# Will this change to a Trainium2 kernel pass its check?

The kernel runs 3 model parts in a row (unet, mamba780, pythia1b) on the 8 cores of one Trainium2 chip. It is written with Tile and Bass and kept as a source tree under src/, which a build step joins into one file. The check builds it, runs it in the instruction-level simulator with the race detector on, and compares the outputs with a reference. The source before the change passes.

## The change

~~~diff
--- a/src/schedule.py
+++ b/src/schedule.py
@@ -25,11 +25,13 @@
     conv.block1(k)
     load.late_dmas(k)
     after_gather(k, 0, k.act)
+    stream.issue_by(k.act, k.sem("w.c"), unet.taps(k, 2, TAPS[2:])[0])
     prep.dmas(k)
     warm(k, 27, k.ps[7])
     conv.convolve1(k)
-    after_gather(k, 0, k.sp)
-    stream.issue(k, unet.L_C2, unet.taps(k, 2, TAPS) + q[:1])
+    after_gather(k, 0, k.sp, k.pool)
+    stream.issue_by(k.pool, k.sem("w.qkv"), pythia.attention(k, "v"))
+    stream.issue(k, unet.L_C2, unet.taps(k, 2, TAPS[:2]) + q[:1])
     conv.block2(k)
     after_sends(k, 1, k.sp, k.act)
     stream.issue(k, unet.L_K, key[:1] + q[1:] + key[1:])
@@ -42,7 +44,7 @@
     conv.block3(k)
     after_gather(k, 2, k.sp)
     first, later = mamba.loads(k)
-    stream.issue(k, mamba.L_U, first + pythia.early(k) + later)
+    stream.issue(k, mamba.L_U, first + pythia.early(k) + later + mamba.output_loads(k))
     after_gather(k, 2, k.pool)
     stream.issue_by(k.pool, k.sem("w.dt"), mamba.dt_loads(k))
     prep.columns(k, k.ps[7])
@@ -60,7 +62,7 @@
     p_prep.keys(k, range(3, 6), (k.ps[0], k.ps[1]), k.ps[7])
 def mamba_stream(k, y0):
     after_gather(k, 4, k.sp)
-    stream.issue(k, mamba.L_O, mamba.output_loads(k) + pythia.values(k) + pythia.up(k, 0) + pythia.up(k, 1))
+    stream.issue(k, pythia.L_VP, pythia.values(k) + pythia.up(k, 0) + pythia.up(k, 1))
     output.own_rows(k, y0)
 def mamba_layer(k, y0):
     b = k.ps
@@ -95,7 +97,7 @@
     k.pool.wait_ge(k.sem("mj.pe"), 6)
     rows.residual(k)
     output.send_rows(k, y0)
-    stream.issue_by(k.pool, k.sem("w.qkv"), pythia.attention(k, "kv"))
+    stream.issue_by(k.pool, k.sem("w.qkv"), pythia.attention(k, "k"))
     rows.repeat(k)
     k.pe.wait_ge(k.sem("mf.ac"), 16)
     ssd.link(k, b[7])
--- a/src/unet/conv.py
+++ b/src/unet/conv.py
@@ -5,6 +5,8 @@
 from src.unet.config import B1, B2, BA, CHUNKS, CUT, G1, G2, GA, POS, S1, S2, TAPS, ZERO
 from src.unet import load
 from src.unet.plan import L_C1, L_C2
+def ready(k, first, third):
+    return [loaded(k, first), loaded(k, first + 1), (k.sem("w.c"), third)]
 def convolve(k, c, w, ready, g, wide, fold, between=None):
     pe, cv = k.pe, k.sem("un.cv")
     def taps(chunks, a, b, begin, end):
@@ -54,8 +56,7 @@
     activate(k, 0, wide, fold, ACT.Silu)
     send(k, 0, "gA")
 def convolve1(k):
-    ready = [loaded(k, L_C1), loaded(k, L_C1 + 1), (k.sem("w.c1"), 48)]
-    convolve(k, 0, k.sb["wc1"], ready, k.sb["gA"], k.ps[4], k.ps[5], load.vectors)
+    convolve(k, 0, k.sb["wc1"], ready(k, L_C1, 48), k.sb["gA"], k.ps[4], k.ps[5], load.vectors)
 def block2(k):
     vec, v, cv = k.sb["vec"], k.dve, k.sem("un.cv")
     wide, fold = k.ps[4][:], k.ps[5][:, 0:128]
@@ -67,7 +68,7 @@
     activate(k, 1, wide, fold, ACT.Silu)
     send(k, 1, "gB")
 def convolve2(k):
-    convolve(k, 1, k.sb["wc2"], [loaded(k, L_C2 + n) for n in range(3)], k.sb["gB"], k.ps[2], k.ps[3])
+    convolve(k, 1, k.sb["wc2"], ready(k, L_C2, 96), k.sb["gB"], k.ps[2], k.ps[3])
 def block3(k):
     s, vec, v, cv, dv = k.sb, k.sb["vec"], k.dve, k.sem("un.cv"), k.sem("un.res")
     v.wait_ge(k.sem("un.h"), 2)
--- a/src/unet/load.py
+++ b/src/unet/load.py
@@ -17,7 +17,7 @@
     for i, name in enumerate(VECTORS[:2]):
         k.act.dma_start(out=s["vrow"][i : i + 1, :], in_=ins[f"unet_{name}"].unsqueeze(0)).then_inc(k.sem("in.v1"), 16)
     load_table(k, SILU)
-    issue_by(k.act, k.sem("w.c1"), taps(k, 1, TAPS[2:])[0])
+    issue_by(k.act, k.sem("w.c"), taps(k, 1, TAPS[2:])[0])
     k.act.wait_ge(k.sem("in.g"), 16)
     k.act.copy(s["groups"][:], s["groups_f"][:]).then_inc(k.sem("in.grp"), 1)
 def late_dmas(k):
--- a/src/unet/plan.py
+++ b/src/unet/plan.py
@@ -54,8 +54,8 @@
     ("ptc", (P, 4, 512), BF, "MA", 12288),
     ("yT", (P, CHUNKS, 384), BF, "YT", 0),
 ]
-L_C1, L_C2, L_Q, L_K, L_QS, L_KS = 0, 2, 5, 6, 7, 8
-LOADS = 9
+L_C1, L_C2, L_Q, L_K, L_QS, L_KS = 0, 2, 4, 5, 6, 7
+LOADS = 8
 def _rows(dst, src):
     by = src.rearrange("(r q) n -> r q n", q=160)
     return [(dst[:, 0:8], src.rearrange("(r q) n -> q r n", q=160)[0:128])] + [(dst[:, 8 + h], by[:, 128 + h : 160 : 2]) for h in range(2)]
~~~

## Review

The change moves weight loads between queues and renumbers load slots. In what order does src/schedule.py place the loads and the work around them?

~~~text
$ cat -n src/schedule.py | sed -n '1,80p'
1	from concourse import mybir
2	from src.common import arena, stream
3	from src.common.exchange import GAIN, PIECES, arrival, on_rank0_wait, sends_done
4	from src.common.kernel import BF
5	from src.common.warm import warm
6	from src.common.tables import EXP, GELU, SILU, SQRT, load_table
7	from src.mamba import conv as m_conv, decay, gate, norm, output as m_output, plan as mamba, prep, proj, rows, ssd
8	from src.pythia import attention as p_attention, ffn, norm as p_norm, output as p_output, plan as pythia, prep as p_prep, qkv as p_qkv
9	from src.unet import attention, conv, load, output, plan as unet
10	from src.unet.config import TAPS
11	def after_sends(k, n, *engs):
12	    for eng in engs:
13	        eng.wait_ge(k.sem(f"agl{n}"), PIECES)
14	def after_gather(k, n, *engs):
15	    for eng in engs:
16	        eng.wait_ge(arrival(k, n, "B"), 16 * (n // 2 + 1))
17	def unet_layer(k):
18	    load.dmas(k)
19	    stream.issue(k, unet.L_C1, unet.taps(k, 1, TAPS[:2]))
20	    q, key = unet.query_key(k, "q"), unet.query_key(k, "k")
21	    load.turn(k)
22	    prep.columns_begin(k)
23	    rows.squares_begin(k)
24	    prep.masks(k)
25	    conv.block1(k)
26	    load.late_dmas(k)
27	    after_gather(k, 0, k.act)
28	    prep.dmas(k)
29	    warm(k, 27, k.ps[7])
30	    conv.convolve1(k)
31	    after_gather(k, 0, k.sp)
32	    stream.issue(k, unet.L_C2, unet.taps(k, 2, TAPS) + q[:1])
33	    conv.block2(k)
34	    after_sends(k, 1, k.sp, k.act)
35	    stream.issue(k, unet.L_K, key[:1] + q[1:] + key[1:])
36	    stream.issue_by(k.act, k.sem("w.v"), unet.value(k))
37	    stream.issue_by(k.act, k.sem("w.o"), unet.out(k))
38	    warm(k, 25, k.ps[0])
39	    conv.convolve2(k)
40	    after_sends(k, 1, k.pool)
41	    stream.issue_by(k.pool, k.sem("w.qkv"), pythia.attention(k, "q"))
42	    conv.block3(k)
43	    after_gather(k, 2, k.sp)
44	    first, later = mamba.loads(k)
45	    stream.issue(k, mamba.L_U, first + pythia.early(k) + later)
46	    after_gather(k, 2, k.pool)
47	    stream.issue_by(k.pool, k.sem("w.dt"), mamba.dt_loads(k))
48	    prep.columns(k, k.ps[7])
49	    prep.diagonals(k)
50	    warm(k, 24, k.ps[5])
51	    attention.run(k, p_prep.dmas)
52	    conv.send(k, 3, "gB")
53	    k.pe.wait_ge(k.sem("un.h"), 8)
54	    p_prep.keys(k, range(0, 3), (k.ps[4], k.ps[5]), k.ps[7])
55	    prep.gains(k)
56	    warm(k, 3, k.ps[7])
57	    output.project(k)
58	    prep.late_gains(k)
59	    p_prep.columns(k, k.ps[6])
60	    p_prep.keys(k, range(3, 6), (k.ps[0], k.ps[1]), k.ps[7])
61	def mamba_stream(k, y0):
62	    after_gather(k, 4, k.sp)
63	    stream.issue(k, mamba.L_O, mamba.output_loads(k) + pythia.values(k) + pythia.up(k, 0) + pythia.up(k, 1))
64	    output.own_rows(k, y0)
65	def mamba_layer(k, y0):
66	    b = k.ps
67	    k.pe.wait_ge(k.sem("pk.ac"), 6)
68	    norm.squares(k)
69	    output.turn_rows(k, b[5])
70	    def aside(k):
71	        proj.dt(k, b[0])
72	        norm.sums(k, b[7])
73	    proj.first(k, (b[3], b[1], b[2]), aside)
74	    decay.steps(k, b[0])
75	    norm.spread(k, b[6])
76	    decay.cumulate(k, b[0])
77	    decay.fades(k, 0, b[7], "mn.dv", 1)
78	    decay.fades(k, 1, b[0], "md.dv", 8)
79	    decay.fades(k, 2, b[6], "mn.dv", 2)
80	    m_conv.pad(k)
~~~

How do stream.issue and stream.issue_by choose the queue and the semaphore, and how does a load's slot number enter?

~~~text
$ cat -n src/common/stream.py | sed -n '1,16p'
1	RING = 8
2	TURN = 48
3	def ring(k, i):
4	    return k.sem(f"w{i % RING}")
5	def loaded(k, i):
6	    return ring(k, i), TURN * (i // RING + 1)
7	def issue(k, first, loads):
8	    for i, parts in enumerate(loads, first):
9	        assert len(parts) == 3
10	        if i >= RING:
11	            k.sp.wait_ge(ring(k, i), TURN * (i // RING))
12	        for dst, src in parts:
13	            k.sp.dma_start(out=dst, in_=src).then_inc(ring(k, i), 16)
14	def issue_by(eng, sem, parts):
15	    for dst, src in parts:
16	        eng.dma_start(out=dst, in_=src).then_inc(sem, 16)
~~~

stream.issue sends through k.sp, one ring semaphore of 8 per load with a wait from load 8 on; issue_by counts 16 per part on a given semaphore. The hazards so far are ring renumbering, w.c and w.qkv counts, and memory taken earlier. Where does unet/plan.py place the tiles?

~~~text
$ cat -n src/unet/plan.py | sed -n '1,74p'
1	from concourse import bass
2	from src.common.kernel import BF, F32, P
3	from src.unet.config import CHUNKS, MINE, POS
4	PLAN = [
5	    ("eye", (P, 128), F32, "CONST", 0),
6	    ("groups", (P, 512), BF, "CONST", 512),
7	    ("groups_f", (P, 512), F32, "UA", 14944),
8	    ("eye_bf", (P, 128), BF, "CONST", 2560),
9	    ("ones_bf", (P, 128), BF, "CONST", 2816),
10	    ("wc1", (P, CHUNKS, 3, MINE), BF, "UW", 0),
11	    ("wc2", (P, CHUNKS, 3, MINE), BF, "UW", 9600),
12	    ("wq", (P, CHUNKS, 192), BF, "UW", 19200),
13	    ("wk", (P, CHUNKS, 192), BF, "UW", 23040),
14	    ("wv", (P, CHUNKS, MINE), BF, "UW", 26880),
15	    ("wo", (P, CHUNKS, MINE), BF, "UW", 30080),
16	    ("gA", (P, CHUNKS, POS), BF, "UG", 0),
17	    ("gB", (P, CHUNKS, POS), BF, "UG", 10240),
18	    ("xt", (P, 4, MINE), BF, "UA", 0),
19	    ("x0", (P, 512), BF, "UA", 1280),
20	    ("x1", (P, 128), BF, "UA", 2304),
21	    ("xn0", (P, 512), F32, "UA", 2560),
22	    ("xn1", (P, 128), F32, "UA", 4608),
23	    ("h0", (P, 512), BF, "UA", 5120),
24	    ("h1", (P, 128), BF, "UA", 6144),
25	    ("vrow", (16, MINE), BF, "UA", 6400),
26	    ("vrow4", (16, 128), BF, "UA", 6720),
27	    ("vec", (P, 11, 2), F32, "UA", 6976),
28	    ("gn_st", (P, 12), F32, "UA", 7072),
29	    ("gn_mv", (P, 4), F32, "UA", 7136),
30	    ("gn_gm", (P, 4), F32, "UA", 7168),
31	    ("gn_hi", (P, 4), BF, "CONST", 1536),
32	    ("gn_lo", (P, 4), BF, "CONST", 1568),
33	    ("gn_ms", (P, 2), F32, "CONST", 1600),
34	    ("gn_sc", (P, 2), F32, "UA", 7200),
35	    ("gn_bi", (P, 2), F32, "UA", 7232),
36	    ("brow", (4, 128), BF, "UA", 7264),
37	    ("brv", (1, MINE), BF, "UA", 7520),
38	    ("bcol", (P, 4), F32, "UA", 7840),
39	    ("bvb", (P, MINE), F32, "UA", 7872),
40	    ("q0", (P, 512), BF, "UA", 8512),
41	    ("k0", (P, 512), BF, "UA", 9536),
42	    ("qs", (P, 256), BF, "UA", 10560),
43	    ("ks", (P, 512), BF, "UA", 11072),
44	    ("v0", (P, 4, MINE), BF, "UA", 12096),
45	    ("negm", (P, 3, 4), BF, "UA", 13376),
46	    ("mrow", (P, 512), BF, "UA", 13408),
47	    ("mrowc", (P, 256), BF, "UA", 14432),
48	    ("rec0", (P, 512), F32, "UA", 14944),
49	    ("rec1", (P, 128), F32, "UA", 16992),
50	    ("inv64", (P, 128), BF, "CONST", 3072),
51	    ("warm", (P, 512), BF, "MA", 26496),
52	    ("neghalf", (P, 128), F32, "CONST", 3456),
53	    ("pt", (P, 2, 4, 512), BF, "UG", 0),
54	    ("ptc", (P, 4, 512), BF, "MA", 12288),
55	    ("yT", (P, CHUNKS, 384), BF, "YT", 0),
56	]
57	L_C1, L_C2, L_Q, L_K, L_QS, L_KS = 0, 2, 5, 6, 7, 8
58	LOADS = 9
59	def _rows(dst, src):
60	    by = src.rearrange("(r q) n -> r q n", q=160)
61	    return [(dst[:, 0:8], src.rearrange("(r q) n -> q r n", q=160)[0:128])] + [(dst[:, 8 + h], by[:, 128 + h : 160 : 2]) for h in range(2)]
62	def taps(k, c, js):
63	    return [_rows(k.sb[f"wc{c}"][:, :, j], k.ins[f"unet_w_c{c}"][j]) for j in js]
64	def query_key(k, x):
65	    dst, src, odd = k.sb[f"w{x}"], k.ins[f"unet_w_{x}"], k.rank(k.sp) % 2
66	    return [_rows(dst[:, :, 0:128], src[:, bass.ds(odd * 192, 128)]), _rows(dst[:, :, 128:192], src[:, 128:192])]
67	def value(k):
68	    dst, src, odd = k.sb["wv"], k.ins["unet_w_v"], k.rank(k.act) % 2
69	    return _rows(dst[:, :, 0:128], src[:, bass.ds(odd * 192, 128)]) + _rows(dst[:, :, 128:160], src[:, bass.ds(odd * 32 + 128, 32)])
70	def out(k):
71	    src, wo = k.ins["unet_w_o"], k.sb["wo"]
72	    by = src.rearrange("(k q) n -> q k n", q=320)
73	    last = src.rearrange("(k q) n -> k q n", q=320)[:, 128:192].rearrange("k (x h) n -> k x (h n)", h=2)
74	    return [(wo[:, 0:8:2], by[0:128]), (wo[:, 1:8:2], by[192:320]), (wo[:, 8:10].rearrange("p h n -> p (h n)"), last)]
~~~

The ring formula in stream.py is known; the load numbers of the second layer are not yet. Which numbers do mamba.L_U and L_O get, what do loads and output_loads write, and where are those tiles?

~~~text
$ cat -n src/mamba/plan.py | sed -n '1,66p'
1	from concourse import bass
2	from src.common.arena import pack
3	from src.common.kernel import BF, F32, P
4	from src.mamba.config import BC, CH, CHUNKS, EXTRA, HEADS, LAST, MINE, ROWS, U, WIDTH
5	from src.unet.plan import LOADS as UNET_LOADS
6	KC = CHUNKS + EXTRA
7	PLAN = pack("CONST", 4096, [("tri", (P, 128), F32), ("ones_f", (P, 128), F32), ("mask4", (P, 512), BF), ("mask_f", (P, 512), F32)])
8	PLAN += pack("MW", 0, [("wub", (P, KC, WIDTH), BF), ("wz", (P, KC, MINE), BF), ("wdt", (P, KC, HEADS), BF)])
9	PLAN += pack("CONST", 1632, [("tri_bf", (P, 128), BF), ("dah", (P, 18), BF), ("dal", (P, 18), BF), ("gT24", (P, 3, 32), BF)])
10	PLAN += pack("MO", 0, [("wor", (P, 3, CH), BF)])
11	PLAN += pack("UG", 0, [("rx", (ROWS, 3, CH), BF), ("r24", (96, 2, CH), BF), ("link", (P, 384), BF), ("put2", (P, 2, 128), BF), ("pb", (P, 2, CH), BF),
12	                       ("ssg24", (LAST, 8), F32), ("ssr", (96, 8, 3), F32)])
13	PLAN += pack("UG", 9216, [("yb", (P, 3, 512), BF)])
14	PLAN += pack("UG", 15360, [("p24", (96, 512), BF)])
15	PLAN += pack("MA", 7680, [("rb", (P, 3, CH), BF)])
16	PLAN += pack("UA", 6400, [
17	    ("E", (P, 18, 128), BF), ("vald", (P, 3, MINE), BF), ("vald2", (P, 2, MINE), BF), ("S1", (P, MINE), BF), ("S2", (P, MINE), BF),
18	    ("ysum", (P, 2, MINE), F32)])
19	PLAN += pack("UA", 19456, [("wcol", (P, 10), BF), ("pick", (P, 80), BF)])
20	PLAN += pack("UA", 2560, [("xrow", (LAST, CH), BF), ("xres", (P, 12, LAST), BF)])
21	PLAN += pack("MA", 0, [("sq", (P, CHUNKS, 384), BF)])
22	PLAN += pack("MA", 0, [("sz", (P, 3, MINE), BF), ("mg", (P, 3, MINE), BF), ("gT", (P, 3, 384), BF), ("sqj", (P, MINE), BF)])
23	PLAN += pack("MA", 7680, [("Rb", (P, 384), F32), ("uS", (P, 5, 392), BF), ("valT", (P, 3, 384), BF), ("putT", (P, 384), BF), ("getT", (P, 384), BF)])
24	PLAN += pack("MA", 16992, [
25	    ("dg", (P, 20, 128), BF), ("dskip", (P, 3, 128), BF), ("mvrow", (17, 128), BF), ("trow", (4, 640), BF), ("brow3", (1, 18), BF),
26	    ("gcol", (P, 17), F32), ("tapc", (P, 20), F32), ("b18", (P, 18), F32), ("skc", (P, 3), F32), ("rst", (P, 3), F32),
27	    ("dx", (P, 18), F32), ("dl", (P, 18), F32), ("dt", (P, 18), F32), ("da", (P, 18), F32), ("na", (P, 6), F32), ("nrl", (P, 18), F32),
28	    ("tot", (P, 18), F32), ("er", (P, 18), F32), ("de", (P, 18), F32), ("et", (P, 18), F32), ("ssq", (P, 3), F32),
29	    ("rs", (96, 3), F32), ("rs24", (24, 1), F32), ("pickx", (P, 80), F32),
30	    ("f2", (P, 12), F32), ("f3", (P, 6), F32)])
31	PLAN += pack("UG", 12288, [("pb2", (P, CH), BF)])
32	PLAN += pack("MA", 16992, [("rxs", (96, 3, 512), BF), ("vald3", (P, MINE), BF)])
33	FIRST = UNET_LOADS
34	L_U, L_UX, L_BC, L_BCX, L_KP, L_Z, L_ZX, L_O = range(FIRST, FIRST + 8)
35	LOADS = FIRST + 8
36	def _rows(dst, src):
37	    by = src.rearrange("(r q) n -> r q n", q=160)
38	    return [(dst[:, 0:8], src.rearrange("(r q) n -> q r n", q=160)[0:128])] + [(dst[:, 8 + h], by[:, 128 + h : 160 : 2]) for h in range(2)]
39	def _extra(dst, src):
40	    last = src[1408:1440].rearrange("(c h) n -> c h n", h=2)
41	    return [(dst[:, 10], src[1280:1408]), (dst[0:96, 11], src[1440:1536]), (dst[0:16, 12:14], last)]
42	def loads(k):
43	    wub, w = k.sb["wub"], {x: k.ins[f"mamba780_w_{x}"] for x in "zu"}
44	    mine = w["u"][:, bass.ds(k.rank(k.sp) * MINE, MINE)]
45	    out = []
46	    for dst, src in ((wub[:, :, U:BC], mine), (wub[:, :, BC:WIDTH], w["u"][:, 3072:3328]), (k.sb["wz"], w["z"])):
47	        out += [_rows(dst, src[0:1280]), _extra(dst, src)]
48	    return out[:4], out[4:]
49	def dt_loads(k):
50	    dst, src = k.sb["wdt"], k.ins["mamba780_w_dt"]
51	    return _rows(dst, src[0:1280]) + _extra(dst, src)
52	def output_loads(k):
53	    by = k.ins["mamba780_w_o"].rearrange("(m p) n -> p m n", p=128)
54	    return [[(k.sb["wor"][:, m], by[:, m]) for m in range(3)]]
55	def vectors(k):
56	    s, ins = k.sb, {x: k.ins[f"mamba780_{x}"] for x in ("g_a", "taps", "dt_bias", "a_log", "skip", "g_o")}
57	    g, r = ins["g_a"], s["mvrow"]
58	    by = g[0:1280].rearrange("(r q) -> r q", q=160)
59	    out = [(r[0:8, :], by[:, 0:128], False)]
60	    out += [(r[8 + h : 9 + h, :].rearrange("o (r c) -> o r c", r=8), by[:, 128 + h : 160 : 2].unsqueeze(0), True) for h in range(2)]
61	    out += [(r[10:11, :], g[1280:1408].unsqueeze(0), False), (r[11:12, 0:96], g[1440:1536].unsqueeze(0), False)]
62	    out += [(r[12 + h : 13 + h, 0:16], g[1408 + h : 1440 : 2].unsqueeze(0), True) for h in range(2)]
63	    out += [(r[14:17, :], ins["g_o"].rearrange("(m p) -> m p", p=128), False)]
64	    mine = ins["taps"][:, bass.ds(k.rank(k.act) * MINE, MINE)]
65	    out += [(s["trow"][:, 0:384], mine, False), (s["trow"][:, 384:640], ins["taps"][:, 3072:3328], False)]
66	    return out + [(s["brow3"][:, 6 * i : 6 * i + 6], ins[x].unsqueeze(0), False) for i, x in enumerate(("dt_bias", "a_log", "skip"))]
~~~

The change uses pythia.L_VP and splits pythia.attention into k and v. Is L_VP defined, what does attention return for one letter, and where do the pythia tiles lie?

~~~text
$ cat -n src/pythia/plan.py | sed -n '1,40p'
1	from src.common.arena import pack
2	from src.common.kernel import BF, F32, P
3	from src.mamba.plan import L_KP, LOADS as MAMBA_LOADS
4	from src.pythia.config import CHUNKS, HEAD, NROWS, OWN, TOK, UP
5	PLAN = pack("PK", 0, [("kT", (P, 2, TOK, 128), BF), ("pwq", (P, CHUNKS, HEAD), BF), ("pwk", (P, CHUNKS, HEAD), BF), ("pwv", (P, CHUNKS, HEAD), BF),
6	                      ("vp", (P, TOK, HEAD), BF)])
7	PLAN += pack("MA", 0, [("kp", (P, TOK, HEAD), BF)])
8	PLAN += pack("UW", 0, [("wup", (P, CHUNKS, 128 * UP), BF)])
9	PLAN += [("wdown", (P, UP, 2048), BF, "MW", 0), ("pwo", (P, 2, 2048), BF, "MW", 32768)]
10	PLAN += pack("SPARE", 3584, [("prow", (NROWS, 128), BF), ("pcol", (P, NROWS), F32), ("rot", (64, 64), BF)])
11	PLAN += pack("UA", 1280, [("y2row", (TOK, 2048), BF)])
12	PLAN += pack("UA", 6400, [
13	    ("xT", (P, CHUNKS, TOK), BF), ("ha", (P, CHUNKS, TOK), BF), ("hm", (P, CHUNKS, TOK), BF), ("pgain", (P, 4, CHUNKS, TOK), BF), ("pt1", (P, CHUNKS, TOK), BF),
14	    ("xf", (P, OWN, TOK), F32), ("xsq", (P, OWN, TOK), BF), ("xh", (P, OWN, TOK), BF), ("rsb", (P, TOK), F32), ("lnm", (P, TOK), F32), ("lnr", (P, TOK), F32),
15	    ("dgs", (TOK, TOK), F32), ("qk", (P, 2, 2, TOK), BF), ("vT", (P, 2, TOK), F32), ("prod", (P, 2, TOK), F32), ("sS", (P, TOK), F32),
16	    ("pe1", (TOK, 130), BF), ("pT", (P, TOK), BF), ("dg2", (TOK, 2, TOK), F32), ("rp", (P, 2, TOK), F32), ("mixT", (P, 2, TOK), BF),
17	    ("upb", (P, UP, TOK), F32), ("hid", (P, UP, TOK), BF), ("eye8", (P, 128), BF)])
18	PLAN += pack("MA", 0, [("rv", (P, 8, 2 * TOK), F32), ("po", (P, CHUNKS, TOK), F32), ("ysl", (P, 2, TOK), F32),
19	                          ("y2s", (TOK, HEAD), BF), ("smx", (TOK, 4), F32)])
20	L_VP, L_UP0, L_UP1, L_PO, L_DN0, L_DN1 = range(MAMBA_LOADS, MAMBA_LOADS + 6)
21	def _thirds(dst, src, cuts):
22	    return [(dst[:, a:b], src[:, a:b]) for a, b in zip(cuts, cuts[1:])]
23	def _rows(x):
24	    return x.rearrange("(k p) n -> p k n", p=128)
25	def early(k):
26	    past = k.ins["pythia1b_k_past"].rearrange("b o s e -> s (b o) e")
27	    return [_thirds(k.sb["kp"], past, (0, 8, 16, 24))]
28	def attention(k, names):
29	    return [(k.sb[f"pw{x}"][:], _rows(k.ins[f"pythia1b_w_{x}"])) for x in names]
30	def values(k):
31	    return [_thirds(k.sb["vp"], k.ins["pythia1b_v_past"].rearrange("b o s e -> s (b o) e"), (0, 8, 16, 24))]
32	def up(k, half):
33	    cuts = (0, 3, 6, 8) if half == 0 else (8, 11, 14, 16)
34	    return [_thirds(k.sb["wup"], _rows(k.ins["pythia1b_w_up"]), cuts)]
35	def down(k, half):
36	    cuts = (0, 2, 3, 4) if half == 0 else (4, 6, 7, 8)
37	    return [_thirds(k.sb["wdown"], _rows(k.ins["pythia1b_w_down"]), cuts)]
38	def out(k):
39	    o, w = _rows(k.ins["pythia1b_w_o"]), k.sb["pwo"]
40	    return [[(w[:, 0], o[:, 0]), (w[:, 1, 0:1024], o[:, 1, 0:1024]), (w[:, 1, 1024:2048], o[:, 1, 1024:2048])]]
~~~

wor alone lies in region MO and pwv has its own bytes in PK. L_VP follows mamba.LOADS, so load numbers stay consistent: 8 to 15 for the second layer, 16 on for the third. Which lines of src/ increment or wait on w.c and w.qkv, and which use a load number?

~~~text
$ grep -rnE 'w\.c|w\.qkv|w\.dt|w\.v|w\.o|loaded\(|L_[A-Z]|LOADS' src
src/mamba/output.py:7:from src.mamba.plan import L_O
src/mamba/output.py:29:    pe.wait_ge(*loaded(k, L_O))
src/mamba/plan.py:5:from src.unet.plan import LOADS as UNET_LOADS
src/mamba/plan.py:33:FIRST = UNET_LOADS
src/mamba/plan.py:34:L_U, L_UX, L_BC, L_BCX, L_KP, L_Z, L_ZX, L_O = range(FIRST, FIRST + 8)
src/mamba/plan.py:35:LOADS = FIRST + 8
src/mamba/prep.py:6:from src.mamba.plan import L_BC, L_BCX, L_U, L_UX, L_Z, L_ZX, vectors
src/mamba/prep.py:69:    for eng, loads in ((k.dve, (L_U, L_UX, L_BC, L_BCX)), (k.act, (L_Z, L_ZX))):
src/mamba/prep.py:71:            eng.wait_ge(*loaded(k, i))
src/mamba/prep.py:79:    v.wait_ge(k.sem("w.dt"), 16 * 6)
src/pythia/output.py:6:from src.pythia.plan import L_DN0, L_DN1, L_PO
src/pythia/output.py:16:    pe.wait_ge(ring(k, L_PO), TURN * (L_PO // RING + 1))
src/pythia/output.py:21:    for load in (L_DN0, L_DN1):
src/pythia/plan.py:3:from src.mamba.plan import L_KP, LOADS as MAMBA_LOADS
src/pythia/plan.py:20:L_VP, L_UP0, L_UP1, L_PO, L_DN0, L_DN1 = range(MAMBA_LOADS, MAMBA_LOADS + 6)
src/pythia/attention.py:4:from src.pythia.plan import L_VP
src/pythia/attention.py:50:    pe.wait_ge(ring(k, L_VP), TURN * (L_VP // RING + 1))
src/pythia/ffn.py:4:from src.pythia.plan import L_UP0, L_UP1
src/pythia/ffn.py:8:    for load in (L_UP0, L_UP1):
src/pythia/qkv.py:8:    pe.wait_ge(k.sem("w.qkv"), 16 * 3)
src/pythia/prep.py:5:from src.pythia.plan import L_KP
src/pythia/prep.py:32:    pe.wait_ge(ring(k, L_KP), TURN * (L_KP // RING + 1))
src/schedule.py:19:    stream.issue(k, unet.L_C1, unet.taps(k, 1, TAPS[:2]))
src/schedule.py:32:    stream.issue(k, unet.L_C2, unet.taps(k, 2, TAPS) + q[:1])
src/schedule.py:35:    stream.issue(k, unet.L_K, key[:1] + q[1:] + key[1:])
src/schedule.py:36:    stream.issue_by(k.act, k.sem("w.v"), unet.value(k))
src/schedule.py:37:    stream.issue_by(k.act, k.sem("w.o"), unet.out(k))
src/schedule.py:41:    stream.issue_by(k.pool, k.sem("w.qkv"), pythia.attention(k, "q"))
src/schedule.py:45:    stream.issue(k, mamba.L_U, first + pythia.early(k) + later)
src/schedule.py:47:    stream.issue_by(k.pool, k.sem("w.dt"), mamba.dt_loads(k))
src/schedule.py:63:    stream.issue(k, mamba.L_O, mamba.output_loads(k) + pythia.values(k) + pythia.up(k, 0) + pythia.up(k, 1))
src/schedule.py:98:    stream.issue_by(k.pool, k.sem("w.qkv"), pythia.attention(k, "kv"))
src/schedule.py:151:    stream.issue(k, pythia.L_PO, pythia.out(k) + pythia.down(k, 0) + pythia.down(k, 1))
src/schedule.py:229:        k.sp.wait_ge(*stream.loaded(k, pythia.L_DN1))
src/common/stream.py:5:def loaded(k, i):
src/unet/output.py:8:    k.pe.wait_ge(k.sem("w.o"), 16 * 3)
src/unet/plan.py:57:L_C1, L_C2, L_Q, L_K, L_QS, L_KS = 0, 2, 5, 6, 7, 8
src/unet/plan.py:58:LOADS = 9
src/unet/conv.py:7:from src.unet.plan import L_C1, L_C2
src/unet/conv.py:57:    ready = [loaded(k, L_C1), loaded(k, L_C1 + 1), (k.sem("w.c1"), 48)]
(48 lines in all)
~~~

w.c now counts two groups of three parts on k.act with waits at 48 and 96. The grep gave src/unet/conv.py line 57 as the line where (w.c1, 48) enters ready. Which lines of this file show the engines that wait for the third tap, and the order of k.act work around the sends?

~~~text
$ cat -n src/unet/conv.py | sed -n '1,80p'
1	from src.common.exchange import PIECES, arrival, gather160
2	from src.common.groupnorm import DVE_STEPS, combine, moments, moments_both
3	from src.common.kernel import ACT, ALU, BF
4	from src.common.stream import loaded
5	from src.unet.config import B1, B2, BA, CHUNKS, CUT, G1, G2, GA, POS, S1, S2, TAPS, ZERO
6	from src.unet import load
7	from src.unet.plan import L_C1, L_C2
8	def convolve(k, c, w, ready, g, wide, fold, between=None):
9	    pe, cv = k.pe, k.sem("un.cv")
10	    def taps(chunks, a, b, begin, end):
11	        for n, j in enumerate(TAPS):
12	            lo, hi = max(a, 1 - j), min(b, POS + 1 - j)
13	            pe.wait_ge(*ready[n])
14	            for ch in chunks:
15	                mm = pe.matmul(wide[:, lo:hi], w[:, ch, j, 0:128], g[:, ch, lo + j - 1 : hi + j - 1], start=(begin and n + ch == 0),
16	                               stop=(end and n == 2 and ch == 7), skip_group_check=True)
17	        return mm
18	    pe.wait_ge(arrival(k, c, "A"), 16)
19	    taps(range(8), 0, CUT - 1, True, False)
20	    pe.wait_ge(arrival(k, c, "F"), 32)
21	    taps((8, 9), 0, POS, False, False)
22	    pe.wait_ge(arrival(k, c, "B"), 16)
23	    taps(range(8), CUT - 1, POS, False, True).then_inc(cv, 1)
24	    if between:
25	        between(k)
26	    for n, j in enumerate(TAPS):
27	        for ch in range(CHUNKS):
28	            for q in range(4):
29	                lo, hi = max(128 * q, 1 - j), min(128 * q + 128, POS + 1 - j)
30	                mm = pe.matmul(fold[32 * q : 32 * q + 32, lo - 128 * q : hi - 128 * q], w[:, ch, j, 128:160], g[:, ch, lo + j - 1 : hi + j - 1],
31	                               start=(n + ch == 0), stop=(n == 2 and ch == CHUNKS - 1), tile_position=(0, 32 * q))
32	    mm.then_inc(cv, 1)
33	def activate(k, n, src0, src1, func):
34	    s, a, h = k.sb, k.act, k.sem("un.h")
35	    if n:
36	        a.wait_ge(k.sem(f"agl{n - 1}"), PIECES)
37	    a.wait_ge(k.sem("gn.dv"), DVE_STEPS * n + 19)
38	    a.activation(s["h0"][:], src0, func, bias=s["gn_bi"][:, 0:1], scale=s["gn_sc"][:, 0:1]).then_inc(h, 1)
39	    a.wait_ge(k.sem("gn.dv"), DVE_STEPS * n + 20)
40	    a.activation(s["h1"][:], src1, func, bias=s["gn_bi"][:, 1:2], scale=s["gn_sc"][:, 1:2]).then_inc(h, 1)
41	def send(k, n, buf):
42	    gather160(k, n, k.sb[buf], k.sb["h0"][:], k.sb["h1"], CUT, k.sem("un.h"), 2 * n + 2)
43	def block1(k):
44	    s, vec, v, a = k.sb, k.sb["vec"], k.dve, k.act
45	    wide, fold = k.ps[0][:].bitcast(BF)[:, 0:512], k.ps[1][:].bitcast(BF)[:, 0:128]
46	    v.wait_ge(k.sem("in.pe"), 1)
47	    k.pe.wait_ge(k.sem("in.grp"), 1)
48	    moments_both(k, 0, wide, fold)
49	    load.first_vectors(k)
50	    combine(k, 0, vec[:, G1], vec[:, B1], vec[:, ZERO])
51	    a.wait_ge(k.sem("gn.dv"), 2)
52	    a.copy(s["x0"][:], wide)
53	    a.copy(s["x1"][:], fold)
54	    activate(k, 0, wide, fold, ACT.Silu)
55	    send(k, 0, "gA")
56	def convolve1(k):
57	    ready = [loaded(k, L_C1), loaded(k, L_C1 + 1), (k.sem("w.c1"), 48)]
58	    convolve(k, 0, k.sb["wc1"], ready, k.sb["gA"], k.ps[4], k.ps[5], load.vectors)
59	def block2(k):
60	    vec, v, cv = k.sb["vec"], k.dve, k.sem("un.cv")
61	    wide, fold = k.ps[4][:], k.ps[5][:, 0:128]
62	    v.wait_ge(k.sem("in.dv"), 9)
63	    for a, src in enumerate((wide, fold)):
64	        v.wait_ge(cv, 1 + a)
65	        moments(k, 1, a, src, vec[:, S1])
66	    combine(k, 1, vec[:, G2], vec[:, B2], vec[:, S1])
67	    activate(k, 1, wide, fold, ACT.Silu)
68	    send(k, 1, "gB")
69	def convolve2(k):
70	    convolve(k, 1, k.sb["wc2"], [loaded(k, L_C2 + n) for n in range(3)], k.sb["gB"], k.ps[2], k.ps[3])
71	def block3(k):
72	    s, vec, v, cv, dv = k.sb, k.sb["vec"], k.dve, k.sem("un.cv"), k.sem("un.res")
73	    v.wait_ge(k.sem("un.h"), 2)
74	    for a, (out, bank, x) in enumerate((("xn0", k.ps[2][:], "x0"), ("xn1", k.ps[3][:, 0:128], "x1"))):
75	        v.wait_ge(cv, 3 + a)
76	        v.scalar_tensor_tensor(s[out][:], bank, vec[:, S2, a : a + 1], s[x][:], ALU.add, ALU.add).then_inc(dv, 1)
77	        v.wait_ge(dv, 1 + a)
78	        moments(k, 2, a, s[out][:], vec[:, ZERO])
79	    combine(k, 2, vec[:, GA], vec[:, BA], vec[:, ZERO])
80	    activate(k, 2, s["xn0"][:], s["xn1"][:], ACT.Identity)
~~~

The change renames the semaphore of the k.act load in src/unet/load.py. What stands on k.act and k.pool before and after that load, and does anything there wait for it?

~~~text
$ cat -n src/unet/load.py | sed -n '1,80p'
1	from concourse import bass
2	from src.common.kernel import ALU, BF
3	from src.common.stream import issue_by
4	from src.common.turn import columns, turn as turn_blocks
5	from src.common.tables import SILU, load_table
6	from src.common.consts import first_table
7	from src.unet.config import S1, TAPS, TIME, VECTORS, ZERO
8	from src.unet.plan import taps
9	NV = len(VECTORS)
10	def dmas(k):
11	    s, ins, ld = k.sb, k.ins, k.sem("in.x")
12	    table = k.nc.inline_tensor(first_table(), name="first_table")
13	    k.act.dma_start(out=s["eye"][:], in_=table[:, 0:128]).then_inc(ld, 16)
14	    k.pool.remote_dma_hostgen_rebase()
15	    k.sp.dma_start(out=s["xt"][:], in_=ins["unet_x"].rearrange("(i p) c -> p i c", p=128)).then_inc(ld, 16)
16	    k.sp.dma_start(out=s["groups_f"][:], in_=table[:, 128:640]).then_inc(k.sem("in.g"), 16)
17	    for i, name in enumerate(VECTORS[:2]):
18	        k.act.dma_start(out=s["vrow"][i : i + 1, :], in_=ins[f"unet_{name}"].unsqueeze(0)).then_inc(k.sem("in.v1"), 16)
19	    load_table(k, SILU)
20	    issue_by(k.act, k.sem("w.c1"), taps(k, 1, TAPS[2:])[0])
21	    k.act.wait_ge(k.sem("in.g"), 16)
22	    k.act.copy(s["groups"][:], s["groups_f"][:]).then_inc(k.sem("in.grp"), 1)
23	def late_dmas(k):
24	    s, ins, lv = k.sb, k.ins, k.sem("in.v")
25	    for i, name in enumerate(VECTORS[2:], 2):
26	        row = ins[f"unet_{name}"]
27	        row = row if name == "time" else row.unsqueeze(0)
28	        k.act.dma_start(out=s["vrow"][i : i + 1, :], in_=row).then_inc(lv, 16)
29	    odd = k.rank(k.act) % 2
30	    for i, x in enumerate("qk"):
31	        row = ins[f"unet_b_{x}"].unsqueeze(0)
32	        k.act.dma_start(out=s["brow"][2 * i : 2 * i + 1, :], in_=row[:, bass.ds(odd * 192, 128)]).then_inc(lv, 16)
33	        for half in (0, 64):
34	            k.act.dma_start(out=s["brow"][2 * i + 1 : 2 * i + 2, half : half + 64], in_=row[:, 128:192]).then_inc(lv, 16)
35	    row = ins["unet_b_v"].unsqueeze(0)
36	    k.act.dma_start(out=s["brv"][:, 0:128], in_=row[:, bass.ds(odd * 192, 128)]).then_inc(lv, 16)
37	    k.act.dma_start(out=s["brv"][:, 128:160], in_=row[:, bass.ds(odd * 32 + 128, 32)]).then_inc(lv, 16)
38	def four(k, n):
39	    src = k.sb["vrow"][0:n, 128:160].unsqueeze(1).to_broadcast([n, 4, 32])
40	    return k.dve.tensor_copy(k.sb["vrow4"][0:n].rearrange("p (j c) -> p j c", j=4), src)
41	def turn(k):
42	    s, v, pe = k.sb, k.dve, k.pe
43	    ld, dv, tp = k.sem("in.x"), k.sem("in.dv"), k.sem("in.pe")
44	    v.memset(s["ones_bf"][:], 1.0)
45	    v.memset(s["inv64"][:], 1.0 / 64)
46	    v.memset(s["neghalf"][:], -0.5)
47	    v.memset(s["warm"][:], 0.0)
48	    v.memset(s["vec"][:, ZERO, :], 0.0)
49	    v.wait_ge(ld, 32)
50	    v.tensor_copy(s["eye_bf"][:], s["eye"][:]).then_inc(dv, 1)
51	    wide, fold, eye = k.ps[0][:].bitcast(BF), k.ps[1][:].bitcast(BF), s["eye_bf"]
52	    pe.wait_ge(dv, 1)
53	    turn_blocks(k, [(dst, s["xt"][:, i, 0:128]) for i, dst in enumerate(columns(wide, 4))])
54	    for i in range(4):
55	        mm = pe.transpose(fold[32 * i : 32 * i + 32, 0:128], s["xt"][:, i, 128:160], eye[:], tile_position=(0, 32 * i))
56	    mm.then_inc(tp, 1)
57	def first_vectors(k):
58	    s, v, pe, dv, tp = k.sb, k.dve, k.pe, k.sem("in.dv"), k.sem("in.pe")
59	    cols = k.ps[2][:].bitcast(BF)
60	    v.wait_ge(k.sem("in.v1"), 32)
61	    four(k, 2).then_inc(dv, 1)
62	    pe.wait_ge(dv, 2)
63	    turn_blocks(k, [(cols[:, 0:2], s["vrow"][0:2, 0:128]), (cols[:, 16:18], s["vrow4"][0:2])]).then_inc(tp, 1)
64	    v.wait_ge(tp, 2)
65	    for tile in range(2):
66	        v.tensor_copy(s["vec"][:, 0:2, tile], cols[:, 16 * tile : 16 * tile + 2]).then_inc(dv, 1)
67	def vectors(k):
68	    s, v, pe, dv, tp = k.sb, k.dve, k.pe, k.sem("in.dv"), k.sem("in.pe")
69	    cols = k.ps[2][:].bitcast(BF)
70	    v.wait_ge(k.sem("in.v"), 16 * (NV - 2 + 8))
71	    four(k, NV).then_inc(dv, 1)
72	    pe.wait_ge(dv, 5)
73	    turn_blocks(k, [(cols[:, 0:NV], s["vrow"][0:NV, 0:128]), (cols[:, 16 : 16 + NV], s["vrow4"][0:NV]), (cols[:, 32:36], s["brow"][:])])
74	    pe.matmul(k.ps[3][:, 0:160], s["ones_bf"][0:1, :], s["brv"][:]).then_inc(tp, 1)
75	    v.wait_ge(tp, 3)
76	    for tile in range(2):
77	        v.tensor_copy(s["vec"][:, 2:NV, tile], cols[:, 16 * tile + 2 : 16 * tile + NV]).then_inc(dv, 1)
78	    v.tensor_copy(s["bcol"][:], cols[:, 32:36])
79	    v.tensor_copy(s["bvb"][:], k.ps[3][:, 0:160]).then_inc(dv, 1)
80	    v.wait_ge(dv, 8)
~~~

Two groups of DMA increments on w.c with no k.act wait on w.c between them pose a question of queue order. Which pages say how DMA completion, queues and semaphores work?

~~~text
$ grep -rnE '[Ss]emaphore.*(race|order|DMA|queue)|queue.*(order|FIFO|complet)|in order' docs
(library or docs, not printed)
~~~

Page engines/05-dma-engines.md, lines 131 to 156, treats queue ordering and two DMAs in flight on one semaphore. Does one queue guarantee that the first group on w.c completes first?

~~~text
$ cat -n docs/trainium-docs/engines/05-dma-engines.md | sed -n '129,155p'
(library or docs, not printed)
~~~

Line 152 of the DMA page says a partial count with two DMAs in flight can be met by the later DMA's engines. Which semaphores of src/ get DMA increments in steps of 16 and which waits use less than the sum?

~~~text
$ grep -rnE 'dma_start|wait_ge\(.*(16|32|48|64|TURN)' src
src/mamba/output.py:47:    pe.wait_ge(k.sem("mg.r24"), 64)
src/mamba/output.py:53:    v.wait_ge(k.sem("mg.r24"), 64)
src/mamba/rows.py:12:    k.pool.wait_ge(k.sem("mr.x"), 16)
src/mamba/rows.py:31:    v.wait_ge(k.sem("mr.s"), 48)
src/mamba/rows.py:53:    k.pool.wait_ge(k.sem("mr.s"), 48)
src/mamba/rows.py:75:        k.act.dma_start(out=dst, in_=src).then_inc(k.sem(f"mo.own{j}"), 16)
src/mamba/rows.py:78:    k.pool.wait_ge(k.sem(f"mo.own{j}"), 48)
src/mamba/prep.py:17:        k.act.dma_start(out=dst, in_=src, allow_slow_non_contiguous=slow).then_inc(ld, 16)
src/mamba/prep.py:18:    k.act.dma_start(out=k.sb["tri"][:], in_=table[:, :]).then_inc(ld, 16)
src/mamba/prep.py:19:    k.act.dma_start(out=k.sb["pickx"][:], in_=pick[:, :]).then_inc(ld, 16)
src/mamba/prep.py:29:    pe.wait_ge(k.sem("mp.ld"), 16 * (NVEC + 2))
src/mamba/prep.py:79:    v.wait_ge(k.sem("w.dt"), 16 * 6)
src/pythia/output.py:16:    pe.wait_ge(ring(k, L_PO), TURN * (L_PO // RING + 1))
src/pythia/output.py:22:        pe.wait_ge(ring(k, load), TURN * (load // RING + 1))
src/pythia/output.py:37:    v.wait_ge(k.sem("po.r"), 16)
src/pythia/attention.py:50:    pe.wait_ge(ring(k, L_VP), TURN * (L_VP // RING + 1))
src/pythia/ffn.py:9:        pe.wait_ge(ring(k, load), TURN * (load // RING + 1))
src/pythia/qkv.py:8:    pe.wait_ge(k.sem("w.qkv"), 16 * 3)
src/pythia/prep.py:11:        k.act.dma_start(out=s["prow"][at : at + n, :], in_=ins[f"pythia1b_{name}"].rearrange("(k p) -> k p", p=128)).then_inc(ld, 16)
src/pythia/prep.py:15:            k.act.dma_start(out=s["prow"][row : row + 1, half : half + ROT], in_=ins[f"pythia1b_{name}"]).then_inc(ld, 16)
src/pythia/prep.py:19:    pe.wait_ge(k.sem("pp.ld"), 16 * NVEC)
src/pythia/prep.py:32:    pe.wait_ge(ring(k, L_KP), TURN * (L_KP // RING + 1))
src/schedule.py:16:        eng.wait_ge(arrival(k, n, "B"), 16 * (n // 2 + 1))
src/schedule.py:100:    k.pe.wait_ge(k.sem("mf.ac"), 16)
src/schedule.py:150:    k.sp.wait_ge(k.sem("mg.r24"), 64)
src/schedule.py:206:    k.pool.wait_ge(k.sem("po.y"), 16)
src/schedule.py:209:    k.pool.wait_ge(k.sem("mg.l"), 16 * 10)
src/schedule.py:210:    k.pool.wait_ge(k.sem("mr.l"), 16 * 3)
src/schedule.py:214:        k.nc.sync.dma_start(out=out, in_=dram)
src/schedule.py:235:        k.nc.sync.dma_start(out=k.outs[2], in_=k.sb["y2row"][:])
src/common/stream.py:11:            k.sp.wait_ge(ring(k, i), TURN * (i // RING))
src/common/stream.py:13:            k.sp.dma_start(out=dst, in_=src).then_inc(ring(k, i), 16)
src/common/stream.py:16:        eng.dma_start(out=dst, in_=src).then_inc(sem, 16)
src/unet/output.py:8:    k.pe.wait_ge(k.sem("w.o"), 16 * 3)
src/unet/output.py:28:    k.sp.dma_start(out=rows_view(dram)[:, :, 0:MINE], in_=k.sb["xt"][:]).then_inc(k.sem("un.own"), 16)
src/unet/conv.py:18:    pe.wait_ge(arrival(k, c, "A"), 16)
src/unet/conv.py:20:    pe.wait_ge(arrival(k, c, "F"), 32)
src/unet/conv.py:22:    pe.wait_ge(arrival(k, c, "B"), 16)
src/unet/load.py:13:    k.act.dma_start(out=s["eye"][:], in_=table[:, 0:128]).then_inc(ld, 16)
src/unet/load.py:15:    k.sp.dma_start(out=s["xt"][:], in_=ins["unet_x"].rearrange("(i p) c -> p i c", p=128)).then_inc(ld, 16)
(52 lines in all)
~~~

On the ring, line 11 in stream.py waits for the earlier load first; for gather arrivals, schedule.py line 16 asks for 16 at gather 0 and 32 at gather 2. The w.c hazard stays open on the order side: k.act issues its second group of 48 with no wait for the first 48.

## Verdict

1. The change lets k.act load the third tap of wc1 and of wc2 on one semaphore, w.c (48 each), loads pwv and wor earlier, and drops one ring load.
2. Ring: L_Q to L_KS become 4 to 7, L_U to L_O 8 to 15, L_VP onward 16 to 21. The issue lists follow these numbers, and stream.py line 11 makes k.sp wait for load i-8 before it issues load i. Closed.
3. Memory: wor is the single tile of MO; pwv has its own bytes in PK (pythia/plan.py line 5); wc2 keeps its place at UW 9600. Closed.
4. w.qkv: v, q and k still give 48, and qkv.py line 8 waits for 48. Closed.
5. w.c: formerly w.c1 had one group, and its wait for 48 was the whole sum. Now convolve1 on k.pe waits for 48, while k.act issues the second group after gather 0. Nothing makes k.act wait for the first 48 or for the k.pe wait in convolve1 before it issues the second group. The DMA page, line 152, says that a later DMA's early engines can fill such a count. A semaphore race is the likely outcome.

Forecast: semaphore race.

## The check

~~~text
tile_stack_unet_mamba780_pythia1b.py: 39 modules, 1897 lines
E   concourse.bass_interp.WorkerRaceCondition: Worker process crashed during simulation: 1 (exit code 1), 3 (exit code 1), 4 (exit code 1), 5 (exit code 1), 6 (exit code 1), 7 (exit code 1)
E   Worker 1 raised bass_rust.SemaphoreRace: PE (I-452) waits for semaphore $104 w_c >= 48, which can be met by Activation (I-267) (incremented it to 16), Activation (I-268) (incremented it to 32), Activation (I-269) (incremented it to 48) and also by Activation (I-386) (incremented it to 64), Activation (I-387) (incremented it to 80), Activation (I-388) (incremented it to 96): on hardware the wait may pass after either.
E   (The other workers' errors are in this exception's `raised`, and on stderr.)
1 failed
~~~

## Finding the cause

The check answered the open question: worker 1 reports that the k.pe wait for w_c at 48 can be met by either k.act group, the hazard of step 5. Now the question is whether one semaphore per load group clears the report and leaves no other.

The message names PE instruction I-452 waiting for w_c at 48, with increments to 16, 32 and 48 by I-267 to I-269 and to 64, 80 and 96 by I-386 to I-388, all from Activation. The first three are the third tap of wc1, issued in src/unet/load.py line 20; the last three are the third tap of wc2, issued in src/schedule.py after after_gather(k, 0, k.act). No k.act wait on w.c stands between them, and the wait in convolve1 on k.pe is not ordered before the second group. Parts of both groups can therefore make up 48 before the wc1 tap has landed. The change set this off by renaming w.c1 to w.c and adding the second group to it. A semaphore for each group gives each wait its whole sum of 3 x 16 = 48.

~~~diff
--- a/src/schedule.py
+++ b/src/schedule.py
@@ -25,7 +25,7 @@
     conv.block1(k)
     load.late_dmas(k)
     after_gather(k, 0, k.act)
-    stream.issue_by(k.act, k.sem("w.c"), unet.taps(k, 2, TAPS[2:])[0])
+    stream.issue_by(k.act, k.sem("w.c2"), unet.taps(k, 2, TAPS[2:])[0])
     prep.dmas(k)
     warm(k, 27, k.ps[7])
     conv.convolve1(k)
--- a/src/unet/conv.py
+++ b/src/unet/conv.py
@@ -6,7 +6,7 @@
 from src.unet import load
 from src.unet.plan import L_C1, L_C2
 def ready(k, first, third):
-    return [loaded(k, first), loaded(k, first + 1), (k.sem("w.c"), third)]
+    return [loaded(k, first), loaded(k, first + 1), (k.sem(third), 48)]
 def convolve(k, c, w, ready, g, wide, fold, between=None):
     pe, cv = k.pe, k.sem("un.cv")
     def taps(chunks, a, b, begin, end):
@@ -56,7 +56,7 @@
     activate(k, 0, wide, fold, ACT.Silu)
     send(k, 0, "gA")
 def convolve1(k):
-    convolve(k, 0, k.sb["wc1"], ready(k, L_C1, 48), k.sb["gA"], k.ps[4], k.ps[5], load.vectors)
+    convolve(k, 0, k.sb["wc1"], ready(k, L_C1, "w.c1"), k.sb["gA"], k.ps[4], k.ps[5], load.vectors)
 def block2(k):
     vec, v, cv = k.sb["vec"], k.dve, k.sem("un.cv")
     wide, fold = k.ps[4][:], k.ps[5][:, 0:128]
@@ -68,7 +68,7 @@
     activate(k, 1, wide, fold, ACT.Silu)
     send(k, 1, "gB")
 def convolve2(k):
-    convolve(k, 1, k.sb["wc2"], ready(k, L_C2, 96), k.sb["gB"], k.ps[2], k.ps[3])
+    convolve(k, 1, k.sb["wc2"], ready(k, L_C2, "w.c2"), k.sb["gB"], k.ps[2], k.ps[3])
 def block3(k):
     s, vec, v, cv, dv = k.sb, k.sb["vec"], k.dve, k.sem("un.cv"), k.sem("un.res")
     v.wait_ge(k.sem("un.h"), 2)
--- a/src/unet/load.py
+++ b/src/unet/load.py
@@ -17,7 +17,7 @@
     for i, name in enumerate(VECTORS[:2]):
         k.act.dma_start(out=s["vrow"][i : i + 1, :], in_=ins[f"unet_{name}"].unsqueeze(0)).then_inc(k.sem("in.v1"), 16)
     load_table(k, SILU)
-    issue_by(k.act, k.sem("w.c"), taps(k, 1, TAPS[2:])[0])
+    issue_by(k.act, k.sem("w.c1"), taps(k, 1, TAPS[2:])[0])
     k.act.wait_ge(k.sem("in.g"), 16)
     k.act.copy(s["groups"][:], s["groups_f"][:]).then_inc(k.sem("in.grp"), 1)
 def late_dmas(k):
~~~

The kernel likely passes: each wait for a third tap then has one group of three increments as its whole sum, and the new loads keep their queues and places. The remaining risk is a second hazard that the first report hid, or a limit on the number of semaphores.

~~~text
tile_stack_unet_mamba780_pythia1b.py: 39 modules, 1897 lines
Relative error of output 0 in the simulator: 2.766e-03
Relative error of output 1 in the simulator: 4.553e-03
Relative error of output 2 in the simulator: 5.439e-03
1 passed
~~~

The fix was run again with one part left out at a time (lines of the changed kernel):
- src/schedule.py:28: needed; without it: E   concourse.bass_interp.DeadlockException: Deadlock detected!
- src/unet/conv.py:9: needed; without it: E   TypeError: expected ScalarInput (int | RuntimeValue | RegisterHandle | Register64Pair | RegisterHandles), got str
- src/unet/conv.py:59: needed; without it: E   AttributeError: 'int' object has no attribute 'replace'
- src/unet/conv.py:71: needed; without it: E   AttributeError: 'int' object has no attribute 'replace'
- src/unet/load.py:20: needed; without it: E   concourse.bass_interp.DeadlockException: Deadlock detected!

## Why

The change put two load groups of k.act on one semaphore, w.c: the third tap of wc1 (src/unet/load.py line 20) and, after gather 0, the third tap of wc2 (src/schedule.py). Each adds 48. In convolve1 k.pe waited for 48, and nothing held the second group back until that wait was met. The check raised SemaphoreRace: PE I-452 waits for w_c >= 48, which Activation I-267 to I-269 and also I-386 to I-388 can meet. With w.c1 and w.c2, each awaited at 48, and both groups still issued by k.act at the same points, the kernel passed.

In these runs, a wait that counted only the first of two load groups on one semaphore failed where the second could be issued before the first had landed; a semaphore for each third-tap group held.

Read before the verdict: src/schedule.py:1-80, src/common/stream.py:1-16, src/unet/plan.py:1-74, src/mamba/plan.py:1-66, src/pythia/plan.py:1-40, src/unet/conv.py:1-80, src/unet/load.py:1-80, docs/trainium-docs/engines/05-dma-engines.md:129-155.
